# Will this change to a Trainium2 kernel pass its check?

The kernel runs 3 model parts in a row (fastc, vitl, phimoe) on the 8 cores of one Trainium2 chip. It is written with Tile and Bass and kept as a source tree under src/, which a build step joins into one file. The check builds it, runs it in the instruction-level simulator with the race detector on, and compares the outputs with a reference. The source before the change passes.

## The change

~~~diff
--- a/src/fastc/ffn.py
+++ b/src/fastc/ffn.py
@@ -13,7 +13,7 @@
     _, rstd = norm.feature_norm(k, tag, norm.chunks_of(x), bank, k.tile("mean512"), idle, scaled=(h[:, :, 0:n], f["gain"]), between=ready)
     switch(k, SILU)
     return h, rstd
-def run(k, f, h, rstd, per_bank, down=None):
+def run(k, f, h, rstd, per_bank, second):
     nc, n, tag = k.nc, f["n"], f["tag"]
     hid, z, b = (k.tile(f"{s}_{tag}") for s in ("hid", "z", "b"))
     ups, total = k.columns[f["b_up"]], c.HID // 128
@@ -41,23 +41,26 @@
             act = nc.scalar.activation(hid[:, m + i, :], out[:, i, :], ACT.Silu, bias=bias[:, i : i + 1])
         flags.up("feed_hidden", act)
     tiles, early = [hid, z, b, rstd, ups[0]], [h, *(k.tile(f"{f['up'].name}{i}") for i in range(f["up"].pieces))]
-    if down is None:
-        feed.run(groups, products, empty, [], None, tiles, early)
-        return
-    out, sums = down[0], [k.arena.banks(i) for i in down[1]]
-    xh = k.tile("xh")
-    def step(m, j):
-        mm = nc.tensor.matmul(sums[m][:, 0:n], lhsT=f["down"].at(k, j, m * 128, m * 128 + 128), rhs=hid[:, j, :], start=j == 0, stop=j == total - 1)
-        if j == total - 1:
-            flags.up("feed_summed", mm)
-    def finish():
-        for m in range(c.CH):
-            flags.wait(nc.vector, "feed_summed", m + 1)
-            flags.up("feed_out", nc.vector.scalar_tensor_tensor(out[m][:], sums[m][:, 0:n], 0.5, xh[:, m, :], OP.mult, OP.add))
-    order = [(m, j) for j in range(total - TAIL) for m in range(c.CH)] + [(m, j) for m in range(c.CH) for j in range(total - TAIL, total)]
-    steps = [(j // per_bank + 1, lambda m=m, j=j: step(m, j)) for m, j in order]
-    tiles += [out[-1], xh, *sums, *(k.tile(f"{f['down'].name}{i}") for i in range(f["down"].pieces))]
-    feed.run(groups, products, empty, steps, finish, tiles, early, out[:-1])
+    steps, finish, more, outs = second(feed, lambda j: j // per_bank + 1)
+    feed.run(groups, products, empty, steps, finish, [*tiles, *more], early, outs)
+def down(k, f, out, banks):
+    nc, n, total = k.nc, f["n"], c.HID // 128
+    hid, xh, sums = k.tile(f"hid_{f['tag']}"), k.tile("xh"), [k.arena.banks(i) for i in banks]
+    def stage(feed, need):
+        def step(m, j):
+            lhs = f["down"].at(k, j, m * 128, m * 128 + 128)
+            mm = nc.tensor.matmul(sums[m][:, 0:n], lhsT=lhs, rhs=hid[:, j, :], start=j == 0, stop=j == total - 1)
+            if j == total - 1:
+                feed.f.up("feed_summed", mm)
+        def finish():
+            for m in range(c.CH):
+                feed.f.wait(nc.vector, "feed_summed", m + 1)
+                feed.f.up("feed_out", nc.vector.scalar_tensor_tensor(out[m][:], sums[m][:, 0:n], 0.5, xh[:, m, :], OP.mult, OP.add))
+        order = [(m, j) for j in range(total - TAIL) for m in range(c.CH)] + [(m, j) for m in range(c.CH) for j in range(total - TAIL, total)]
+        steps = [(need(j), lambda m=m, j=j: step(m, j)) for m, j in order]
+        tiles = [out[-1], xh, *sums, *(k.tile(f"{f['down'].name}{i}") for i in range(f["down"].pieces))]
+        return steps, finish, tiles, out[:-1]
+    return stage
 def residual(k, x, f):
     half, xh = k.tile("half_b"), k.tile("xh")
     k.nc.vector.tensor_scalar(half[:], k.cols(f["b_down"], c.CH), 0.5, None, OP.mult)
--- a/src/fastc/leave.py
+++ b/src/fastc/leave.py
@@ -13,16 +13,31 @@
 def residual(k, turned):
     for (part, _, n), ps in zip(PARTS, turned):
         k.nc.vector.scalar_tensor_tensor(k.tile(f"res_{part}")[:], k.tile("b_row")[0:n, :], 0.5, ps[0:n, :], OP.mult, OP.add)
-def finish(k, which, hid, ring):
-    nc = k.nc
-    part, at, n = PARTS[which]
+def first(k, bank):
+    nc, hid, res, ps = k.nc, k.tile("hid_f2"), k.tile("res_b"), k.arena.banks(bank)
+    _, at, n = PARTS[0]
+    def stage(feed, need):
+        def step(j):
+            mm = nc.tensor.matmul(ps[0:n, :], lhsT=hid[:, j, at : at + n], rhs=c.W_F2DOWN.at(k, j, 0, c.D), start=j == 0, stop=j == 15)
+            if j == 15:
+                feed.f.up("feed_summed", mm)
+        def finish():
+            feed.f.wait(nc.vector, "feed_summed", 1)
+            feed.f.up("feed_out", nc.vector.scalar_tensor_tensor(res[:], ps[0:n, :], 0.5, res[:], OP.mult, OP.add))
+        weights = [k.tile(f"{c.W_F2DOWN.name}{i}") for i in range(c.W_F2DOWN.pieces)]
+        return [(need(j), lambda j=j: step(j)) for j in range(16)], finish, [res, ps, *weights], ()
+    return stage
+def second(k, ring):
+    _, at, n = PARTS[1]
+    res, ps = k.tile("res_a"), ring.next()
+    held_rows(k, ps[0:n, :], lambda j: k.tile("hid_f2")[:, j, at : at + n], lambda j: c.W_F2DOWN.at(k, j, 0, c.D), 16)
+    k.nc.vector.scalar_tensor_tensor(res[:], ps[0:n, :], 0.5, res[:], OP.mult, OP.add)
+def norm_out(k, which):
+    part, _, n = PARTS[which]
     res, y0 = k.tile(f"res_{part}"), k.tile(f"y0_{part}")
-    ps = ring.next()
-    held_rows(k, ps[0:n, :], lambda j: hid[:, j, at : at + n], lambda j: c.W_F2DOWN.at(k, j, 0, c.D), 16)
-    nc.vector.scalar_tensor_tensor(res[:], ps[0:n, :], 0.5, res[:], OP.mult, OP.add)
     mean, rstd = norm.row_stats(k, f"r{part}", res[:], k.tile("eps5"))
-    nc.vector.scalar_tensor_tensor(res[:], res[:], mean, k.tile("g_out")[0:n, :], OP.subtract, OP.mult)
-    nc.vector.scalar_tensor_tensor(y0[:], res[:], rstd, k.tile("b_out")[0:n, :], OP.mult, OP.add)
+    k.nc.vector.scalar_tensor_tensor(res[:], res[:], mean, k.tile("g_out")[0:n, :], OP.subtract, OP.mult)
+    k.nc.vector.scalar_tensor_tensor(y0[:], res[:], rstd, k.tile("b_out")[0:n, :], OP.mult, OP.add)
 def send(k):
     gather.rows(k, [(k.tile(f"y0_{p}")[:], k.tile(f"y0_all_{p}")) for p in "ba"])
 def store(k):
--- a/src/schedule.py
+++ b/src/schedule.py
@@ -35,8 +35,7 @@
         bufs = consts.plan("start", "p_out") + f_plan.bufs() + v_plan.bufs() + p_plan.bufs()
         k = Ctx(tc, ins, outs, stack, bufs, STAGES)
         with tc.manual_schedule():
-            fastc(k)
-            vitl(k)
+            vitl(k, fastc(k))
             phimoe(k)
 def fastc(k):
     ar = k.arena
@@ -59,7 +58,7 @@
     h = f_ffn.normed(k, k.tile("x0"), f_config.FFN1, high, lambda: turn(k, "early", high), (0, 4, 0))
     f_ffn.residual(k, k.tile("x0"), f_config.FFN1)
     x1 = [k.tile(f"x1_{m}") for m in range(f_config.CH)]
-    f_ffn.run(k, f_config.FFN1, *h, 2, (x1, [4, 5, 6, 7]))
+    f_ffn.run(k, f_config.FFN1, *h, 2, f_ffn.down(k, f_config.FFN1, x1, [4, 5, 6, 7]))
     k.stream.gate(switch(k, LOGS))
     f_load.qkv_weights(k)
     v_load.first(k)
@@ -94,23 +93,27 @@
     ar.enter("f2")
     turned = f_leave.turn(k, k.tile("x3"), Ring(ar, [6, 7]))
     h = f_ffn.normed(k, k.tile("x3"), f_config.FFN2, Ring(ar, [4, 5]), idle=(0, 3, 6))
-    f_ffn.run(k, f_config.FFN2, *h, 3)
+    f_leave.residual(k, turned)
+    v_fold.column(k)
+    f_ffn.run(k, f_config.FFN2, *h, 3, f_leave.first(k, 5))
     switch(k, LOGS)
-    f_leave.residual(k, turned)
     ar.enter("leave")
     k.exchange.open(k.tile("vx_all"), parts=2)
-    f_leave.finish(k, 0, k.tile("hid_f2"), high)
-    v_fold.biases(k, low)
+    f_leave.norm_out(k, 0)
+    biases = v_fold.biases(k, low)
     warm(k, 8, 3)
-def vitl(k):
+    return biases
+def vitl(k, biases):
     ar = k.arena
     low, high, wide = Ring(ar, [0, 1, 2, 3]), Ring(ar, [4, 5, 6, 7]), Ring(ar, [6, 7])
     ar.enter("v_in")
     switch(k, LOGS)
     v_qkv.spread(k, low)
+    biases()
     v_fold.weights(k, range(3, 4))
     v_qkv.constants(k)
-    f_leave.finish(k, 1, k.tile("hid_f2"), low)
+    f_leave.second(k, low)
+    f_leave.norm_out(k, 1)
     f_leave.send(k)
     v_mix.residual(k)
     warm(k, 8, 3)
--- a/src/vitl/fold.py
+++ b/src/vitl/fold.py
@@ -6,12 +6,13 @@
         nc.gpsimd.tensor_scalar(half[:, 0, :], raw[:, c.IN + j, :], k.col("v_g_a", c.IN + j), None, OP.mult)
         nc.gpsimd.tensor_scalar(half[:, 1, :], raw[:, j, :], k.col("v_g_a", j), None, OP.mult)
         nc.gpsimd.tensor_tensor(out[:, j, :], half[:, 0, :], half[:, 1, :], OP.add)
+def column(k):
+    k.nc.vector.tensor_copy(k.tile("vb_col")[:], k.cols("v_b_a", c.CH))
 def biases(k, ring):
     nc, raw, b = k.nc, k.tile("vw_raw"), k.tile("vb_col")
-    nc.vector.tensor_copy(b[:], k.cols("v_b_a", c.CH))
     ps = ring.next()
     for i in range(3):
         for j in range(c.CH):
             nc.tensor.matmul(ps[:, i : i + 1], lhsT=raw[:, j, i * 128 : i * 128 + 128], rhs=b[:, j : j + 1], start=j == 0, stop=j == c.CH - 1)
-    nc.vector.tensor_tensor(k.tile("vb_qkv")[:], ps[:, 0:3], k.cols("v_b_q", 3), OP.add)
+    return lambda: nc.vector.tensor_tensor(k.tile("vb_qkv")[:], ps[:, 0:3], k.cols("v_b_q", 3), OP.add)
 
--- a/src/vitl/plan.py
+++ b/src/vitl/plan.py
@@ -7,8 +7,8 @@
         Buf("vw_raw", [P, c.CH, 384], BF16, "f1", "v_in"),
         Buf("vw_half", [P, 2, 384], F32, "attn", "v_in"),
         Buf("vw_qkv", [P, c.IN, 384], BF16, "attn", "v_attn"),
-        Buf("vb_col", [P, c.CH], BF16, "leave", "leave"),
-        Buf("vb_qkv", [P, 3], F32, "leave", "v_attn"),
+        Buf("vb_col", [P, c.CH], BF16, "f2", "leave"),
+        Buf("vb_qkv", [P, 3], F32, "v_in", "v_attn"),
         Buf("vx_n", [P, c.HALF], BF16, "v_in", "v_in"),
         Buf("vx_own", [P, c.IN, c.OWN], BF16, "v_in", "v_in"),
         Buf("vx_all", [P, 8, c.IN, c.OWN], BF16, "leave", "v_attn"),
~~~

## Review

The change moves row group PARTS[0] of the second feed-forward output into the interleaved feed and defers a bias add. The diff takes banks from k.arena and changes the spans of vb_col and vb_qkv. This read of src/common/arena.py asks how banks and tiles are placed and entered into a stage.

~~~text
$ cat -n src/common/arena.py | sed -n '1,66p'
1	from typing import NamedTuple
2	from src.common.types import F32, P, PSUM, width_of
3	SBUF_BYTES = 206 * 1024
4	BANK_BYTES = 2048
5	BANKS = 8
6	class Buf(NamedTuple):
7	    name: str
8	    shape: list
9	    dtype: object
10	    first: str
11	    last: str
12	    @property
13	    def nbytes(self):
14	        cells = 1
15	        for n in self.shape[1:]:
16	            cells *= n
17	        return -(-cells * width_of(self.dtype) // 32) * 32
18	def weight_bufs(w, first, last, dtype):
19	    each = lambda s, i: s if isinstance(s, str) else s[i]
20	    return [Buf(f"{w.name}{i}", w.shape(), dtype, each(first, i), each(last, i)) for i in range(w.pieces)]
21	def layout(bufs, stages):
22	    at = {s: i for i, s in enumerate(stages)}
23	    placed, where = [], {}
24	    order = sorted(bufs, key=lambda b: -b.nbytes * (1 + at[b.last] - at[b.first]))
25	    for b in order:
26	        lo, hi = at[b.first], at[b.last]
27	        assert lo <= hi, b
28	        busy = sorted((o, o + n) for o, n, f, l in placed if f <= hi and lo <= l)
29	        off = 0
30	        for start, end in busy:
31	            if off + b.nbytes <= start:
32	                break
33	            off = max(off, end)
34	        assert off + b.nbytes <= SBUF_BYTES, f"no room for {b.name}: {off} + {b.nbytes}"
35	        assert b.name not in where, b.name
36	        placed.append((off, b.nbytes, lo, hi))
37	        where[b.name] = off
38	    return where
39	class Arena:
40	    def __init__(self, tc, stack, bufs, stages):
41	        self.bufs = {b.name: b for b in bufs}
42	        self.where = layout(bufs, stages)
43	        self.sbuf = stack.enter_context(tc.tile_pool(name="arena", bufs=1))
44	        self.psum = stack.enter_context(tc.tile_pool(name="banks", bufs=1, space=PSUM))
45	        self.live, self.order, self.now = {}, list(stages), 0
46	    def enter(self, stage):
47	        assert self.order.index(stage) >= self.now, stage
48	        self.now = self.order.index(stage)
49	    def tile(self, name):
50	        b = self.bufs[name]
51	        span = self.order.index(b.first), self.order.index(b.last)
52	        assert span[0] <= self.now <= span[1], f"{name} used in stage {self.order[self.now]}, planned {b.first} to {b.last}"
53	        if name not in self.live:
54	            self.live[name] = self.sbuf.tile(b.shape, b.dtype, name=name, tag=name, offset=self.where[name])
55	        return self.live[name]
56	    def banks(self, first, count=1, dtype=F32):
57	        cols = count * BANK_BYTES // width_of(dtype)
58	        tag = f"bank{first}x{count}{dtype}"
59	        return self.psum.tile([P, cols], dtype, name=tag.replace(".", "_"), tag=tag, offset=first * BANK_BYTES)
60	class Ring:
61	    def __init__(self, arena, firsts, width=1):
62	        self.arena, self.firsts, self.width, self.turn = arena, list(firsts), width, 0
63	    def next(self, dtype=F32):
64	        first = self.firsts[self.turn % len(self.firsts)]
65	        self.turn += 1
66	        return self.arena.banks(first, self.width, dtype)
~~~

arena.py line 52 asserts the planned stages of each tile and lines 26 to 37 place overlapping spans apart. src/schedule.py is the file whose call order the change alters. This read asks the present order of stages, rings and calls.

~~~text
$ cat -n src/schedule.py | sed -n '1,80p'
1	from contextlib import ExitStack
2	from src.common import consts
3	from src.common.arena import Ring
4	from src.common.context import Ctx
5	from src.common.params import turn
6	from src.common.tables import LOGS, SILU, switch
7	from src.common.warm import warm
8	from src.fastc import attend as f_attend
9	from src.fastc import config as f_config
10	from src.fastc import conv as f_conv
11	from src.fastc import ffn as f_ffn
12	from src.fastc import leave as f_leave
13	from src.fastc import load as f_load
14	from src.fastc import mix as f_mix
15	from src.fastc import plan as f_plan
16	from src.fastc import qkv as f_qkv
17	from src.fastc import rope as f_rope
18	from src.phimoe import attend as p_attend
19	from src.phimoe import leave as p_leave
20	from src.phimoe import load as p_load
21	from src.phimoe import plan as p_plan
22	from src.phimoe import prepare as p_prepare
23	from src.phimoe import qkv as p_qkv
24	from src.vitl import attend as v_attend
25	from src.vitl import fold as v_fold
26	from src.vitl import leave as v_leave
27	from src.vitl import load as v_load
28	from src.vitl import mix as v_mix
29	from src.vitl import mlp as v_mlp
30	from src.vitl import plan as v_plan
31	from src.vitl import qkv as v_qkv
32	STAGES = ["start", "f1", "qkv", "attn", "mix", "conv", "f2", "leave", "v_in", "v_attn", "v_mix", "v_up", "v_down", "v_leave", "p_in", "p_attn", "p_out"]
33	def run(tc, ins, outs):
34	    with ExitStack() as stack:
35	        bufs = consts.plan("start", "p_out") + f_plan.bufs() + v_plan.bufs() + p_plan.bufs()
36	        k = Ctx(tc, ins, outs, stack, bufs, STAGES)
37	        with tc.manual_schedule():
38	            fastc(k)
39	            vitl(k)
40	            phimoe(k)
41	def fastc(k):
42	    ar = k.arena
43	    low, high, one = Ring(ar, [0, 1, 2, 3]), Ring(ar, [4, 5, 6, 7]), Ring(ar, [7])
44	    f_load.first_weights(k)
45	    pid = f_load.window(k)
46	    started = switch(k, LOGS)
47	    f_load.vectors(k, "early", f_config.EARLY, k.nc.sync)
48	    f_rope.load(k, pid)
49	    f_conv.edges(k, pid)
50	    consts.make(k)
51	    f_load.turn_window(k, low)
52	    k.stream.gate(started)
53	    f_load.second_weights(k)
54	    f_load.early_weights(k)
55	    ar.enter("f1")
56	    f_qkv.constants(k)
57	    k.exchange.open(*f_qkv.landing(k))
58	    f_rope.copies(k)
59	    h = f_ffn.normed(k, k.tile("x0"), f_config.FFN1, high, lambda: turn(k, "early", high), (0, 4, 0))
60	    f_ffn.residual(k, k.tile("x0"), f_config.FFN1)
61	    x1 = [k.tile(f"x1_{m}") for m in range(f_config.CH)]
62	    f_ffn.run(k, f_config.FFN1, *h, 2, (x1, [4, 5, 6, 7]))
63	    k.stream.gate(switch(k, LOGS))
64	    f_load.qkv_weights(k)
65	    v_load.first(k)
66	    f_load.vectors(k, "late", f_config.LATE, k.nc.sync)
67	    v_load.vectors(k)
68	    f_load.rows(k)
69	    f_qkv.weights(k)
70	    ar.enter("qkv")
71	    f_rope.turn(k, low)
72	    f_qkv.normed(k, x1, high)
73	    f_qkv.project(k, low, high)
74	    f_qkv.send(k)
75	    turn(k, "late", low)
76	    turn(k, "vitl", low)
77	    warm(k, 4, 3)
78	    ar.enter("attn")
79	    k.stream.gate(f_qkv.place(k))
80	    f_load.late_weights(k)
~~~

This read asks the calls from line 80 on, around f2, leave and v_in.

~~~text
$ cat -n src/schedule.py | sed -n '80,159p'
80	    f_load.late_weights(k)
81	    k.exchange.open(k.tile("mix_got"))
82	    f_conv.diagonals(k)
83	    v_fold.weights(k, range(3))
84	    f_attend.run(k)
85	    ar.enter("mix")
86	    f_mix.send(k)
87	    f_mix.pair(k)
88	    f_mix.project(k, x1, k.tile("x2"), low)
89	    ar.enter("conv")
90	    f_conv.gated(k, k.tile("x2"), high, low)
91	    v_load.second(k)
92	    out = f_conv.taps(k, low)
93	    f_conv.project(k, out, k.tile("x2"), k.tile("x3"), Ring(ar, [4, 5]), high)
94	    ar.enter("f2")
95	    turned = f_leave.turn(k, k.tile("x3"), Ring(ar, [6, 7]))
96	    h = f_ffn.normed(k, k.tile("x3"), f_config.FFN2, Ring(ar, [4, 5]), idle=(0, 3, 6))
97	    f_ffn.run(k, f_config.FFN2, *h, 3)
98	    switch(k, LOGS)
99	    f_leave.residual(k, turned)
100	    ar.enter("leave")
101	    k.exchange.open(k.tile("vx_all"), parts=2)
102	    f_leave.finish(k, 0, k.tile("hid_f2"), high)
103	    v_fold.biases(k, low)
104	    warm(k, 8, 3)
105	def vitl(k):
106	    ar = k.arena
107	    low, high, wide = Ring(ar, [0, 1, 2, 3]), Ring(ar, [4, 5, 6, 7]), Ring(ar, [6, 7])
108	    ar.enter("v_in")
109	    switch(k, LOGS)
110	    v_qkv.spread(k, low)
111	    v_fold.weights(k, range(3, 4))
112	    v_qkv.constants(k)
113	    f_leave.finish(k, 1, k.tile("hid_f2"), low)
114	    f_leave.send(k)
115	    v_mix.residual(k)
116	    warm(k, 8, 3)
117	    v_qkv.project(k, high)
118	    ar.enter("v_attn")
119	    v_load.third(k)
120	    p_load.cache(k)
121	    f_leave.store(k)
122	    k.exchange.open(k.tile("v_got"))
123	    v_attend.run(k)
124	    ar.enter("v_mix")
125	    v_mix.send(k)
126	    warm(k, 5, 3)
127	    v_mix.project(k, high)
128	    warm(k, 8, 3)
129	    v_mix.normed(k, high)
130	    ar.enter("v_up")
131	    v_load.fourth(k)
132	    p_load.run(k)
133	    switch(k, SILU)
134	    v_mlp.bias(k)
135	    v_mlp.run(k)
136	    ar.enter("v_down")
137	    switch(k, LOGS)
138	    ar.enter("v_leave")
139	    v_leave.next_layer(k)
140	def phimoe(k):
141	    ar = k.arena
142	    low, high = Ring(ar, [0, 1, 2, 3]), Ring(ar, [4, 5, 6, 7])
143	    turn(k, "phimoe", low)
144	    p_prepare.keys(k, high)
145	    p_prepare.rotation(k)
146	    p_prepare.mask(k)
147	    warm(k, 3, 3)
148	    ar.enter("p_in")
149	    v_leave.send(k)
150	    p_qkv.normed(k, low)
151	    p_qkv.project(k, low)
152	    ar.enter("p_attn")
153	    k.exchange.open(k.tile("p_all"), k.tile("y2"), parts=2)
154	    p_attend.scores(k, low)
155	    p_qkv.values(k, low)
156	    p_attend.softmax(k)
157	    p_leave.residual(k, high)
158	    warm(k, 2, 3)
159	    p_attend.mix(k, low)
~~~

schedule.py lines 103 to 113 show that the deferred bias bank now stays unread past warm and spread. The open hazards are that bank being overwritten and the moved bytes. This listing asks which lines take ring banks.

~~~text
$ grep -rnE '\.next\(|\.banks\(|ring|low|high' src/fastc
src/fastc/mix.py:15:def project(k, x, out, ring):
src/fastc/mix.py:18:        ps = ring.next()
src/fastc/rope.py:20:def turn(k, ring):
src/fastc/rope.py:22:    ps = ring.next(BF16)
src/fastc/leave.py:6:def turn(k, x, ring):
src/fastc/leave.py:9:        out.append(ring.next())
src/fastc/leave.py:16:def finish(k, which, hid, ring):
src/fastc/leave.py:20:    ps = ring.next()
src/fastc/conv.py:18:def gated(k, x, bank, ring):
src/fastc/conv.py:22:    fold = lambda: folded.append(norm.fold_bias(k, both, c.W_PW1, "b_c", "b_pw1", ring))
src/fastc/conv.py:33:            ps = ring.next()
src/fastc/conv.py:49:def taps(k, ring):
src/fastc/conv.py:52:        ps = ring.next()
src/fastc/conv.py:57:def project(k, conv, x, out, bank, ring):
src/fastc/conv.py:66:        ps = ring.next()
src/fastc/ffn.py:47:    out, sums = down[0], [k.arena.banks(i) for i in down[1]]
src/fastc/load.py:8:    low = k.nc.s_assert_within(pid * c.A - ((pid + 7) // 8) * c.HALO, 0, c.TOKENS - c.HALO)
src/fastc/load.py:9:    high = k.nc.s_assert_within(pid * c.B + (c.FIRST_B + c.B) - (pid // 7) * c.HALO, 0, c.TOKENS - c.HALO)
src/fastc/load.py:10:    rows = [(0, 84, 1, b + 48), (40, 48, 0, b), (4, 36, 0, pid * c.A), (0, 4, 0, low), (84, 4, 1, high)]
src/fastc/load.py:33:def turn_window(k, ring):
src/fastc/load.py:37:        ps = ring.next(BF16)
src/fastc/qkv.py:28:def project(k, ring, ring_v):
src/fastc/qkv.py:33:        ps = cut(ring.next(), hi - lo)
src/fastc/qkv.py:45:        ps = cut(ring.next(), n)
src/fastc/qkv.py:51:        ps = cut(ring_v.next(), hi - lo)
~~~

schedule.py line 104 calls warm(k, 8, 3) right after the bias matmuls. This listing asks which common files take ring banks and what bank warm writes.

~~~text
$ grep -rnE '\.next\(|\.banks\(|ring\b|def |critical|matmul\(' src/common
src/common/params.py:3:def plan(group, vectors, load, turned, last):
src/common/params.py:10:def load(k, group, vectors, sources, engine=None):
src/common/params.py:21:def turn(k, group, bank):
src/common/params.py:24:    ps = bank.next(BF16)
src/common/params.py:27:def whole(ap):
src/common/flags.py:2:    def __init__(self, tc):
src/common/flags.py:4:    def enter(self, names):
src/common/flags.py:9:    def up(self, name, inst):
src/common/flags.py:13:    def wait(self, engine, name, count):
src/common/flags.py:18:    def close(self, done, finished):
src/common/norm.py:5:def plan(tag, chunks, n, first, last):
src/common/norm.py:11:def feature_norm(k, tag, x, bank, mean, idle=(0, 4, 6), idle_bank=3, scaled=None, between=lambda: None):
src/common/norm.py:16:    ps = bank.next()
src/common/norm.py:21:        nc.tensor.matmul(ps[:, 0:n], lhsT=mean[:], rhs=rhs, start=c == 0, stop=c == chunks - 1)
src/common/norm.py:36:    ps = bank.next()
src/common/norm.py:38:        nc.tensor.matmul(ps[:, 0:n], lhsT=mean[:], rhs=xb[:, c, :], start=c == 0, stop=c == chunks - 1)
src/common/norm.py:44:def chunks_of(x):
src/common/norm.py:46:def apply_features(k, cen, rstd, out, gain, bias):
src/common/norm.py:55:def fold_bias(k, out, w, shift, bias, ring):
src/common/norm.py:59:    ps = ring.next()
src/common/norm.py:62:            nc.tensor.matmul(ps[:, m : m + 1], lhsT=w.at(k, c, m * 128, m * 128 + 128), rhs=b[:, c : c + 1], start=c == 0, stop=c == w.chunks - 1)
src/common/norm.py:64:def row_plan(tag, first, last):
src/common/norm.py:66:def row_stats(k, tag, x, eps):
src/common/norm.py:71:def row_finish(k, tag, rows, pieces, eps):
src/common/norm.py:79:def row_apply(k, out, x, stats):
src/common/warm.py:1:def warm(k, count, bank):
src/common/warm.py:2:    zero, ps = k.tile("zero"), k.arena.banks(bank)
src/common/warm.py:4:        k.nc.tensor.matmul(ps[:], lhsT=zero[:, 0:128], rhs=zero[:], start=True, stop=True)
src/common/arena.py:13:    def nbytes(self):
src/common/arena.py:18:def weight_bufs(w, first, last, dtype):
src/common/arena.py:21:def layout(bufs, stages):
src/common/arena.py:40:    def __init__(self, tc, stack, bufs, stages):
src/common/arena.py:46:    def enter(self, stage):
src/common/arena.py:49:    def tile(self, name):
src/common/arena.py:56:    def banks(self, first, count=1, dtype=F32):
src/common/arena.py:61:    def __init__(self, arena, firsts, width=1):
src/common/arena.py:63:    def next(self, dtype=F32):
src/common/arena.py:66:        return self.arena.banks(first, self.width, dtype)
src/common/listing.py:2:    def __init__(self, kind, index, engine, ns, rank, after):
src/common/listing.py:4:def order(ops, hop):
(107 lines in all)
~~~

warm.py lines 2 and 4 write the bank given, 3 here; norm.py lines 16 and 36 take banks from a given ring. The open question is the bank of the bias matmuls. This read asks how many low turns conv.py takes.

~~~text
$ cat -n src/fastc/conv.py | sed -n '16,68p'
16	    for i in range(c.TAPS * c.CH):
17	        k.nc.gpsimd.tensor_scalar(diag[:, i, :], eye[:], k.col("taps", i), 0.5, OP.mult, OP.mult)
18	def gated(k, x, bank, ring):
19	    nc, h, glu, n = k.nc, k.tile("h_c"), k.tile("glu"), c.WIN
20	    half, gate, value, both = k.tile("half_b"), k.tile("gate"), k.tile("value"), k.tile("b_glu")
21	    folded = []
22	    fold = lambda: folded.append(norm.fold_bias(k, both, c.W_PW1, "b_c", "b_pw1", ring))
23	    _, rstd = norm.feature_norm(k, "c", norm.chunks_of(x), bank, k.tile("mean512"), (0, 1, 0), scaled=(h, "g_c"), between=fold)
24	    switch(k, SILU)
25	    folded[0]()
26	    nc.vector.tensor_scalar(half[:], both[:, c.CH :], 0.5, None, OP.mult)
27	    edge, e = k.tile("edge"), c.HALO
28	    def mask(m):
29	        for i, at in ((0, 0), (1, n - e)):
30	            nc.vector.tensor_scalar(glu[:, m, at : at + e], glu[:, m, at : at + e], edge[:, i : i + 1], None, OP.mult)
31	    for m in range(c.CH + 1):
32	        if m < c.CH:
33	            ps = ring.next()
34	            a, g = ps[:, 0:n], ps[:, n : 2 * n]
35	            held_weights(k, g, c.W_PW1, lambda j: h[:, j, :], c.D + m * 128, c.D + m * 128 + 128)
36	            held_weights(k, a, c.W_PW1, lambda j: h[:, j, :], m * 128, m * 128 + 128)
37	            t, v = gate[:, m % 2, :], value[:, m % 2, :]
38	            nc.vector.tensor_tensor(t, g, rstd[:], OP.mult)
39	            nc.scalar.activation(t, t, ACT.Tanh, scale=0.5, bias=half[:, m : m + 1])
40	            nc.vector.tensor_tensor(v, a, rstd[:], OP.mult)
41	            nc.scalar.activation(v, v, ACT.Identity, bias=both[:, m : m + 1])
42	        if m:
43	            out = glu[:, m - 1, :]
44	            nc.vector.scalar_tensor_tensor(out, gate[:, (m - 1) % 2, :], 1.0, value[:, (m - 1) % 2, :], OP.add, OP.mult)
45	            if m > 1:
46	                mask(m - 2)
47	    mask(c.CH - 1)
48	    switch(k, LOGS)
49	def taps(k, ring):
50	    nc, diag, glu, out = k.nc, k.tile("tap_diag"), k.tile("glu"), []
51	    for m in range(c.CH):
52	        ps = ring.next()
53	        for j in range(c.TAPS):
54	            nc.tensor.matmul(ps[:, 0 : c.OUT], lhsT=diag[:, j * c.CH + m, :], rhs=glu[:, m, j : j + c.OUT], start=j == 0, stop=j == c.TAPS - 1)
55	        out.append(ps[:, 0 : c.OUT])
56	    return out
57	def project(k, conv, x, out, bank, ring):
58	    nc, act, u = k.nc, k.tile("act"), k.tile("conv")
59	    cen, rstd = norm.feature_norm(k, "dw", conv, bank, k.tile("mean512"), idle_bank=6)
60	    switch(k, SILU)
61	    for m in range(c.CH):
62	        nc.vector.tensor_tensor(u[:, m, :], cen[:, m, :], rstd[:], OP.mult)
63	        nc.scalar.activation(act[:, m, :], u[:, m, :], ACT.Silu, scale=k.col("g_dw", m), bias=k.col("b_dw", m))
64	    switch(k, LOGS)
65	    for m in range(c.CH):
66	        ps = ring.next()
67	        held_weights(k, ps[:, 0 : c.OUT], c.W_PW2, lambda j: act[:, j, :], m * 128, m * 128 + 128)
68	        nc.vector.scalar_tensor_tensor(out[:, m, :], ps[:, 0 : c.OUT], k.col("b_pw2", m), x[:, m, c.HALO : c.HALO + c.OUT], OP.add, OP.add)
~~~

The grep showed ring.next at load.py line 37 in turn_window. This read asks how often that line, the first user of the low ring, runs.

~~~text
$ cat -n src/fastc/load.py | sed -n '30,40p'
30	def late_weights(k):
31	    for weight in (c.W_O, c.W_PW1, c.W_PW2, c.W_F2UP, c.W_F2DOWN):
32	        weight.load(k)
33	def turn_window(k, ring):
34	    nc, tok, x0 = k.nc, k.tile("x_tok"), k.tile("x0")
35	    n = c.HALF
36	    for j in range(2):
37	        ps = ring.next(BF16)
38	        for i in range(c.CH):
39	            nc.tensor.transpose(ps[:, i * n : i * n + n], tok[:, j, i * 128 : i * 128 + 128], k.tile("eye")[0:n, 0:n])
40	        nc.vector.tensor_copy(x0[:, :, j * n : j * n + n], ps[:, 0 : c.CH * n].rearrange("p (c n) -> p c n", n=n))
~~~

The grep showed ring.next at mix.py line 18 inside project. This read asks how many low turns the loop around it takes.

~~~text
$ cat -n src/fastc/mix.py | sed -n '12,21p'
12	def pair(k):
13	    pairs = k.tile("mix_got")[:].rearrange("p (i two) t -> p i two t", two=2)
14	    k.nc.vector.tensor_copy(pairs[c.HEAD :, :, 0, :], pairs[0 : c.HEAD, :, 1, :])
15	def project(k, x, out, ring):
16	    nc, got = k.nc, k.tile("mix_got")
17	    for m in range(c.CH):
18	        ps = ring.next()
19	        first = held_weights(k, ps[:, 0 : c.WIN], c.W_O, lambda r: got[:, 2 * r, :], m * 128, m * 128 + 128)
20	        m or k.stream.gate(first)
21	        nc.vector.scalar_tensor_tensor(out[:, m, :], ps[:, 0 : c.WIN], k.col("b_o", m), x[m][:], OP.add, OP.add)
~~~

schedule.py lines 107 to 117 build a fresh low ring on banks 0 to 3 for the vitl part and give it first to spread. This read asks which engines and banks spread uses and who reads vb_qkv afterwards.

~~~text
$ cat -n src/vitl/qkv.py | sed -n '1,44p'
1	from src.common import norm
2	from src.common.types import ACT, BF16, OP
3	from src.vitl import config as c
4	def constants(k):
5	    nc = k.nc
6	    nc.gpsimd.memset(k.tile("v_ext2")[:, :, :, c.HEAD : c.HEAD + 1], 1.0)
7	    for h in range(2):
8	        nc.gpsimd.memset(k.tile(f"v_q{h}")[c.HEAD :, :], 0.0)
9	        nc.gpsimd.memset(k.tile(f"v_k{h}")[c.HEAD :, :], 0.0)
10	        nc.gpsimd.memset(k.tile(f"v_k{h}")[c.HEAD : c.HEAD + 1, :], 1.0)
11	def spread(k, ring):
12	    nc, xn, own, al = k.nc, k.tile("vx_n"), k.tile("vx_own"), k.tile("vx_all")
13	    y0 = k.tile("y0_b")
14	    norm.row_apply(k, xn[:], y0[:], norm.row_stats(k, "v0", y0[:], k.tile("eps5")))
15	    ps = ring.next(BF16)
16	    for j in range(c.IN):
17	        nc.tensor.transpose(ps[:, j * 128 : j * 128 + 128], xn[:, j * 128 : j * 128 + 128], k.tile("eye")[:])
18	    nc.vector.tensor_copy(own[:].rearrange("p c t -> p (c t)"), ps[:, 0:512])
19	    for at in (slice(0, 2), slice(2, 4)):
20	        k.exchange.send([(al[:, :, at, :], own[:, at, :])], acquire=[al[:, :, at, :]], repeat="R p c t -> S p R c t")
21	def project(k, ring):
22	    nc, al, w = k.nc, k.tile("vx_all"), k.tile("vw_qkv")
23	    bias = k.tile("vb_qkv")
24	    jobs = [(half, i, name, ring.next()) for half in range(2) for i, name in enumerate("qk")]
25	    for part in (range(0, 2), range(2, c.IN)):
26	        for half, i, name, ps in jobs:
27	            for j in part:
28	                out = ps[:].rearrange("p (r t) -> p r t", t=c.OWN)
29	                mm = nc.tensor.matmul(out, lhsT=w[:, j, i * 128 : i * 128 + 128], rhs=al[:, half * 4 : half * 4 + 4, j, :], start=j == 0, stop=j == c.IN - 1)
30	    k.stream.gate(mm)
31	    for half, i, name, ps in jobs:
32	        tokens = slice(half * 512, half * 512 + 512)
33	        nc.scalar.activation(k.tile(f"v_{name}0")[0 : c.HEAD, tokens], ps[0 : c.HEAD, :], ACT.Identity, bias=bias[0 : c.HEAD, i : i + 1])
34	        nc.vector.tensor_scalar(k.tile(f"v_{name}1")[0 : c.HEAD, tokens], ps[c.HEAD :, :], bias[c.HEAD :, i : i + 1], None, OP.add)
35	def values(k):
36	    nc, al, w, v = k.nc, k.tile("vx_all"), k.tile("vw_qkv"), k.tile("v_ext2")
37	    def make(bank, half):
38	        for r in range(4):
39	            for j in range(c.IN):
40	                mm = nc.tensor.matmul(bank[:, r * 128 : r * 128 + 128], lhsT=al[:, half * 4 + r, j, :], rhs=w[:, j, 256:], start=j == 0, stop=j == c.IN - 1)
41	        return mm
42	    def put(bank, half):
43	        return nc.scalar.copy(v[:, half * 4 : half * 4 + 4, :, 0 : c.HEAD], bank[:].rearrange("p (r h d) -> p r h d", r=4, h=2))
44	    return [(lambda bank, half=half: make(bank, half), lambda bank, half=half: put(bank, half)) for half in range(2)]
~~~

spread writes a fresh low bank before the deferred read. This listing of the written pages on the chip and on Tile asks which pages mention manual scheduling or overlapping pool offsets.

~~~text
$ grep -rnE 'tile_critical|manual_schedule|overlap' docs
(library or docs, not printed)
~~~

The lines gave low turns of 2 in turn_window, 4 in mix.project, 1 plus 4 in gated, 4 in taps. The grep showed ring.next at qkv.py lines 33 and 45, and ring_v.next at line 51. This read asks the number of the group calls.

~~~text
$ cat -n src/fastc/qkv.py | sed -n '57,76p'
57	    products(*GROUPS[0])
58	    products(*GROUPS[1])
59	    rotate(*GROUPS[0], 0)
60	    total(*GROUPS[0], 0)
61	    products(*GROUPS[2])
62	    rotate(*GROUPS[1], 1)
63	    values(0, 3)
64	    total(*GROUPS[1], 1)
65	    rotate(*GROUPS[2], 0)
66	    values(3, 4)
67	    total(*GROUPS[2], 0)
68	def send(k):
69	    flat = lambda t: t[:].rearrange("p s x t -> p s (x t)")
70	    k.exchange.turn_over([(flat(k.tile("qkv_got")), flat(k.tile("qkv_own")))], "R p S t -> S p R t")
71	def place(k):
72	    got = k.tile("qkv_got")
73	    for x, name in ((1, "k_aug"), (0, "q_aug")):
74	        for part, first, n in PARTS:
75	            start = c.FIRST_B if part == "b" else 0
76	            dst = k.tile(name)[0 : c.HEAD, start : start + 8 * n].rearrange("p (r t) -> p r t", t=n)
~~~

qkv.py lines 57 to 67 give 3 products and 3 totals, so 6 low turns; params.py line 24 takes 1. The grep in docs pointed to programming-models/02-tile.md, line 48 on tiles placed by offset. This read asks what Tile does with a tile whose bytes a later overlapping tile has written.

~~~text
$ cat -n docs/trainium-docs/programming-models/02-tile.md | sed -n '40,92p'
(library or docs, not printed)
~~~

By 02-tile.md line 48, the first write to a tile placed by offset comes after all use of the tiles that were written there before it, and by line 184 a manual region opened without engines= keeps every engine in written order. rope.py line 22 and norm.py line 59 each take one turn. This asks what the check of the changed kernel prints.

## Verdict

1. The change runs the first row group inside the FFN2 feed and returns the vb_qkv add from v_fold.biases as a closure, called after v_qkv.spread.
2. Before, fold.py line 16 read the bias bank right behind its matmuls, so the bank had its last use before spread took one.
3. Low turns in fastc before biases: turn_window 2, rope.turn 1, qkv.project 6 (3 products, 3 totals), params.turn 2, mix.project 4, gated 5 (fold 1, chunks 4), taps 4. The sum is 24; 24 mod 4 is 0, so biases takes bank 0.
4. vitl builds a new low ring (schedule.py line 107), so spread's BF16 bank (vitl/qkv.py line 15) is also bank 0. By 02-tile.md line 48 its transposes wait for the last use of the bias tile, now the vector add. That add stands behind spread's vector copy (line 18) in manual order, and the copy waits for the transposes. This cycle weighs most.
5. SBUF: vb_col spans f2 to leave, vb_qkv v_in to v_attn, matching the calls; arena.py lines 26 to 37 keep overlapping spans apart. The room after these moves was not computed and stays open, likely harmless.

Forecast: deadlock.

## The check

~~~text
tile_stack_fastc_vitl_phimoe.py: 44 modules, 1719 lines
E   concourse.bass_interp.DeadlockException: Deadlock detected!
E   Tile vw_down0_2102 (needed by I-3922, InstRemoteWaitInc from src/common/stream.py:16) is waiting for a slot of tag 'vw_down0' (without tag= or offset=, a tile's tag is its name) of pool 'arena' (bufs=1); live tiles on the bytes of that tag's free slots: w_f2down1_848, w_f2down2_853.
E   Tile bank0x1dt_bfloat16_2001 (needed by I-2002, InstMatmult from src/vitl/qkv.py:17) is waiting for a slot of tag 'bank0x1dt.bfloat16' of pool 'banks' (bufs=1); live tiles on the bytes of that tag's free slots: bank0x1dt_float32_1958.
E   If tiles on the same bytes must be live at the same time, give one of them other bytes, for example with offset= or a larger ring window.
Core 0 deadlocked waiting for tile slot vw_down0_2102 (space=SB, bytes=1048576, tag=Some("vw_down0_arena_95")) in I-3922
Core 0 deadlocked waiting for tile slot bank0x1dt_bfloat16_2001 (space=PSUM, bytes=262144, tag=Some("bank0x1dt.bfloat16_banks_98")) in I-2002
(cores stuck: [0]; every core's waits and its program are in check.log)
1 failed
~~~

## Finding the cause

The output names a bfloat16 tile of bank 0 for src/vitl/qkv.py line 17, blocked by a live float32 tile of bank 0, and another wait for a slot of tag vw_down0, with w_f2down1 and w_f2down2 live on its bytes. This listing asks which instructions check.log shows waiting on these tiles.

~~~text
$ grep -rnE 'bank0x1dt_float32_1958|w_f2down1_848|fold\.py:|leave\.py:(29|3[0-9])|waiting for a slot|I-2002\b' check.log
7:Core 0, ins I-2003, InstMatmult from src/vitl/qkv.py:17 deadlocked waiting for instruction I-2002, InstMatmult from src/vitl/qkv.py:17 to start in instruction I-2003
8:Core 0, ins I-2004, InstMatmult from src/vitl/qkv.py:17 deadlocked waiting for instruction I-2002, InstMatmult from src/vitl/qkv.py:17 to start in instruction I-2004
11:Core 0, ins I-2005, InstMatmult from src/vitl/qkv.py:17 deadlocked waiting for instruction I-2002, InstMatmult from src/vitl/qkv.py:17 to start in instruction I-2005
15:Core 0, ins I-2006, InstTensorCopy from src/vitl/qkv.py:18 deadlocked waiting for instruction I-2002, InstMatmult from src/vitl/qkv.py:17 to complete in instruction I-2006
24:Core 0, ins I-2012, InstTensorTensor from src/vitl/fold.py:17 deadlocked waiting for instruction I-2006, InstTensorCopy from src/vitl/qkv.py:18 to start in instruction I-2012
25:Core 0, ins I-2013, InstTensorScalarPtr from src/vitl/fold.py:6 deadlocked waiting for instruction I-2010, InstRemoteWaitInc from src/common/exchange.py:24 to start in instruction I-2013
26:Core 0, ins I-2014, InstTensorScalarPtr from src/vitl/fold.py:7 deadlocked waiting for instruction I-2013, InstTensorScalarPtr from src/vitl/fold.py:6 to start in instruction I-2014
27:Core 0, ins I-2015, InstTensorTensor from src/vitl/fold.py:8 deadlocked waiting for instruction I-2013, InstTensorScalarPtr from src/vitl/fold.py:6 to complete in instruction I-2015
28:Core 0, ins I-2015, InstTensorTensor from src/vitl/fold.py:8 deadlocked waiting for instruction I-2014, InstTensorScalarPtr from src/vitl/fold.py:7 to complete in instruction I-2015
29:Core 0, ins I-2017, InstMemset from src/vitl/qkv.py:6 deadlocked waiting for instruction I-2015, InstTensorTensor from src/vitl/fold.py:8 to start in instruction I-2017
52:Core 0, ins I-2045, InstTensorScalarPtr from src/fastc/leave.py:34 deadlocked waiting for instruction I-2044, InstMatmult from src/common/project.py:7 to complete in instruction I-2045
53:Core 0, ins I-2045, InstTensorScalarPtr from src/fastc/leave.py:34 deadlocked waiting for instruction I-2012, InstTensorTensor from src/vitl/fold.py:17 to start in instruction I-2045
54:Core 0, ins I-2048, InstBNStats from src/common/norm.py:69 deadlocked waiting for instruction I-2045, InstTensorScalarPtr from src/fastc/leave.py:34 to complete in instruction I-2048
58:Core 0, ins I-2053, InstTensorScalarPtr from src/fastc/leave.py:39 deadlocked waiting for instruction I-2045, InstTensorScalarPtr from src/fastc/leave.py:34 to complete in instruction I-2053
59:Core 0, ins I-2053, InstTensorScalarPtr from src/fastc/leave.py:39 deadlocked waiting for instruction I-2048, InstBNStats from src/common/norm.py:69 to complete in instruction I-2053
60:Core 0, ins I-2053, InstTensorScalarPtr from src/fastc/leave.py:39 deadlocked waiting for instruction I-2050, InstBNStatsAggregate from src/common/norm.py:73 to complete in instruction I-2053
[cut]
~~~

check.log line 7 and its neighbours show the matmuls and copy of spread waiting for I-2002, and line 24 shows the bias add at fold.py line 17 waiting for that copy. This asks whether a bias bank from the high ring, banks 4 to 7, removes the cycle.

The message says that I-2002, the first transpose of spread (src/vitl/qkv.py line 17), waits for the bytes of bank 0, held by the float32 tile 1958, the bias sums. biases takes the 25th low turn of fastc (24 before it, 24 mod 4 is 0), and spread takes turn 0 of a new low ring, so both lie in bank 0. check.log line 24 has the add at fold.py line 17 waiting for I-2006, the copy at qkv.py line 18, and line 15 has that copy waiting for I-2002. I-2002 waits for the last use of the bias tile, which is that add. The change set this off by returning the add from biases and calling it behind spread in vitl. The wait of vw_down0 for the bytes of w_f2down1 and w_f2down2 likely follows, since the matmuls of leave.py line 33, which read them, stand behind I-2002 in written order.

~~~diff
--- a/src/schedule.py
+++ b/src/schedule.py
@@ -100,7 +100,7 @@
     ar.enter("leave")
     k.exchange.open(k.tile("vx_all"), parts=2)
     f_leave.norm_out(k, 0)
-    biases = v_fold.biases(k, low)
+    biases = v_fold.biases(k, high)
     warm(k, 8, 3)
     return biases
 def vitl(k, biases):
~~~

The build likely orders everything, since the bias sums then lie in one of banks 4 to 7 while warm writes bank 3 and spread writes bank 0; v_qkv.project takes banks 4 to 7 only behind the bias add. The check likely passes.

~~~text
tile_stack_fastc_vitl_phimoe.py: 44 modules, 1719 lines
Relative error of output 0 in the simulator: 3.855e-03
Relative error of output 1 in the simulator: 4.753e-03
Relative error of output 2 in the simulator: 5.989e-03
1 passed
~~~

## Why

The changed kernel fails at the build, in Tile's scheduler. biases takes the 25th turn of fastc's low ring, and spread the first turn of vitl's new low ring; both are bank 0. The change moved the vector add that reads the bias sums (src/vitl/fold.py line 17) behind spread. check.log shows that add waiting for spread's copy (src/vitl/qkv.py line 18), and the copy waiting for transpose I-2002, while the message has I-2002 waiting for bank 0's bytes, held by a live float32 tile. Passing high instead of low to biases was the one edit, and the check passed, with the add still behind spread.

Here, bias sums and spread's transposes sharing bank 0 held with the add ahead of spread and failed with it behind, while sums in another bank held with the add behind.

Read before the verdict: src/common/arena.py:1-66, src/schedule.py:1-80, src/schedule.py:80-159, src/fastc/conv.py:16-68, src/fastc/load.py:30-40, src/fastc/mix.py:12-21, src/vitl/qkv.py:1-44, src/fastc/qkv.py:57-76, docs/trainium-docs/programming-models/02-tile.md:40-92.
